# Will this change to a Trainium2 kernel pass its check?

The kernel runs 3 model parts in a row (ditl, santa, persimmon) on the 8 cores of one Trainium2 chip. It is written with Tile and Bass and kept as a source tree under src/, which a build step joins into one file. The check builds it, runs it in the instruction-level simulator with the race detector on, and compares the outputs with a reference. The source before the change passes.

## The change

~~~diff
--- a/src/common/norm.py
+++ b/src/common/norm.py
@@ -1,7 +1,7 @@
 from src.common.types import ADD, BF16, MUL, POW, SUB
 def stats(nc, s, x, work, i):
     return s.dve.up(nc.vector.bn_stats(out=work[:, 6 * i : 6 * i + 6], in_=x))
-def normalise(nc, s, out, x, work, groups, eps, minus_half, rows=slice(0, 128), between=None):
+def normalise(nc, s, out, x, work, groups, eps, minus_half, rows=slice(0, 128)):
     w, at = work[rows], 6 * groups
     nc.vector.wait_ge(s.dve.sem, s.dve.n)
     n = s.dve.up(nc.vector.bn_aggr(out=w[:, at : at + 2], in_=w[:, :at]))
@@ -10,8 +10,6 @@
     nc.gpsimd.wait_ge(s.dve.sem, n)
     r = w[:, at + 3 : at + 4]
     n = s.pool.up(nc.gpsimd.tensor_tensor(out=r, in0=w[:, at + 2 : at + 3], in1=minus_half[rows], op=POW))
-    if between:
-        between()
     nc.vector.wait_ge(s.pool.sem, n)
     return [s.dve.up(nc.vector.tensor_scalar(out=out[:, i * 512 : (i + 1) * 512], in0=part, scalar1=w[:, at : at + 1], scalar2=r, op0=SUB, op1=MUL))
             for i, part in enumerate(x)]
--- a/src/ditl/attention.py
+++ b/src/ditl/attention.py
@@ -2,7 +2,7 @@
 from src.common.section import section
 from src.common.types import BF16, MUL
 from src.ditl import config as cfg
-from src.ditl import qkv
+from src.ditl import mod, qkv
 def unit(env, m, g, h):
     nc, c, index = env.nc, env.consts, 2 * g + h
     lo, free = 64 * h, 64 - 64 * h
@@ -50,7 +50,12 @@
 def run(env, m):
     c = env.consts
     with section(env, "a_attention") as s:
-        Pipeline(env, s, cfg.SCALE).run([unit(env, m, g, h) for g in range(2) for h in range(2)], lambda: qkv.last(env, m, s))
+        ps, late = env.arena.bank(7), []
+        early = {
+            (0, 2): lambda: late.append(mod.partial(env, m, s, 1, ps[:, 264:296], ps[:, 296:424])) or next(late[0]),
+            (0, 4): lambda: next(late[0], None),
+        }
+        Pipeline(env, s, cfg.SCALE).run([unit(env, m, g, h) for g in range(2) for h in range(2)], lambda: qkv.last(env, m, s), early)
         s.free(s.pe, m.q, m.k, m.v, m.pt, m.mw, m.mixq, c.ident, *env.arena.banks(*range(8)))
         s.free(s.dve, m.q, m.mw, m.rec, m.mixq, c.blocks, *env.arena.banks(*range(8)))
         s.free(s.act, m.pt, *env.arena.banks(*range(8)))
--- a/src/ditl/layer.py
+++ b/src/ditl/layer.py
@@ -19,7 +19,6 @@
     for name in ("b_mod", "b_up"):
         pack.load(nc.sync, name, env.ins["ditl_" + name])
     bias.load(nc.sync, m.brow, [env.ins[name][:] for name in ("ditl_b_o", "ditl_b_down")])
-    weights.mod(env, 1)
     return pack
 def attention_half(env):
     nc, tc = env.nc, env.tc
@@ -39,17 +38,17 @@
         qkv.fold(env, m, 1)
         pack.turn(nc, env.arena.bank(7), c.ident)
         pack.out(nc, m.bmod[:], "b_mod", "b_up")
-        mod.compute(env, m, 1, 0)
-        exchange.gather(cc, 3, m.z1[:], m.part1[:], "R i f -> S R (i f)")
-        warm.up(env, 5, 7, 1)
+        warm.up(env, 8, 7)
         qkv.first(env, m)
         consts.build_sums(env)
         qkv.second(env, m)
         env.stream.hold()
+        weights.mod(env, 1)
         weights.out(env)
         weights.up(env, range(0, 8))
         mod.load_gates(env, m)
         attention.run(env, m)
+        exchange.gather(cc, 3, m.z1[:], m.part1[:], "R i f -> S R (i f)")
         for g, mix in enumerate((m.mix0, m.mix1)):
             exchange.scatter(cc, 4, m.mixes[:, :, g, :], mix[:], "R p (S i) -> S p R i", wait=g == 1, acquire=m.mixes[:])
         mod.columns(env, m, 1)
--- a/src/ditl/ln.py
+++ b/src/ditl/ln.py
@@ -8,17 +8,17 @@
     with section(env, "a_ln1") as s:
         for i in range(2):
             norm.stats(nc, s, m.x[:, i * 512 : (i + 1) * 512], m.work, i)
-        part = mod.partial(env, m, s, 0)
-        ready = norm.normalise(nc, s, m.xn[:], norm.chunks(m.x), m.work, 2, cfg.EPS, c.minus_half, between=lambda: next(part))[-1]
-        next(part, None)
+        ready = norm.normalise(nc, s, m.xn[:], norm.chunks(m.x), m.work, 2, cfg.EPS, c.minus_half)[-1]
+        for _ in mod.partial(env, m, s, 0, a.bank(0), a.bank(1)[:, 0:128]):
+            pass
         one, two = norm.turn(nc, s, norm.places(env, 2, 8), [m.xn[:, k:1024:8] for k in range(8)], c.ident[:], [ready] * 2)
         for i, (eng, up, n, lo, hi, copy) in enumerate(((nc.vector, s.dve, one, 0, 5, nc.vector.tensor_copy), (nc.scalar, s.act, two, 5, 8, nc.scalar.copy))):
             eng.wait_ge(s.pe.sem, n)
             src = a.bank(2 + i).bitcast(BF16)[:, 0 : (hi - lo) * 128].rearrange("p (k g i) -> p g k i", k=hi - lo, g=2)
             up.up(copy(m.xt[:, :, lo:hi, :], src))
-        s.free(s.dve, m.x, m.xn, m.work, m.xt, c.minus_half, *a.banks(2))
+        s.free(s.dve, m.x, m.xn, m.work, m.xt, c.minus_half, *a.banks(0, 2))
         s.free(s.act, m.xt, *a.banks(2))
-        s.free(s.pe, c.ident, m.xn, *a.banks(2))
+        s.free(s.pe, c.ident, m.xn, *a.banks(0, 2))
         s.free(s.pool, m.work, c.minus_half)
 def second(env, m, s):
     nc, c = env.nc, env.consts
--- a/src/ditl/mod.py
+++ b/src/ditl/mod.py
@@ -16,23 +16,19 @@
     nc.vector.tensor_tensor(out=m.srow[:], in0=m.th[:], in1=m.cond[:], op=MUL)
     nc.tensor.matmul(ps, m.srow[:], c.ones[0:1, 0:1], start=True, stop=True)
     nc.vector.tensor_copy(m.sc[:], ps)
-def partial(env, m, s, part):
+def partial(env, m, s, part, ps, t):
     nc, c, n, w = env.nc, env.consts, TILES[part], env.stream.get(f"a_mod{part}")
-    ps, t, rows = env.arena.bank(0), env.arena.bank(1), (m.part0, m.part1)[part]
+    rows = (m.part0, m.part1)[part]
     for i in range(n):
         last = nc.tensor.matmul(ps[:, i : i + 1], w[:, i * 128 : (i + 1) * 128], m.sc[:], start=True, stop=True)
     nc.vector.wait_ge(s.pe.sem, s.pe.up(last))
     nc.tensor.wait_ge(s.dve.sem, s.dve.up(nc.vector.tensor_copy(m.own[:, 0:n], ps[:, 0:n])))
-    k = s.pe.up(nc.tensor.transpose(t[0:n, 0:128], m.own[:, 0:n], c.ident32[:]))
-    s.free(s.pe, w, m.sc, m.own, c.ident32, *env.arena.banks(0))
+    k = s.pe.up(nc.tensor.transpose(t[0:n], m.own[:, 0:n], c.ident32[:]))
+    s.free(s.pe, w, m.sc, m.own, c.ident32)
     yield
     nc.vector.wait_ge(s.pe.sem, k)
-    s.dve.up(nc.vector.tensor_copy(rows[:], t[0:n, 0:128]))
-    s.free(s.dve, m.own, rows, *env.arena.banks(0))
-def compute(env, m, part, which):
-    with section(env, f"a_mod{part}", which) as s:
-        for _ in partial(env, m, s, part):
-            pass
+    s.dve.up(nc.vector.tensor_copy(rows[:], t[0:n]))
+    s.free(s.dve, m.own, rows)
 def first_columns(env, m, s, ps):
     nc, c = env.nc, env.consts
     for h in range(2):
--- a/src/ditl/pipeline.py
+++ b/src/ditl/pipeline.py
@@ -38,7 +38,7 @@
             nc.vector.wait_ge(s.pe.sem, s.pe.up(last))
             unit.norm(s, self.out(k))
             self.late = (unit, self.out(k), s.dve.n) if unit.after else None
-    def run(self, units, early):
+    def run(self, units, early, steps):
         nc, s = self.nc, self.s
         for step in range(8):
             self.score(units, 0, step)
@@ -63,6 +63,8 @@
                 if before:
                     self.weigh(units, *before)
                 before = (k, j, self.freed[b])
+                if (k, j) in steps:
+                    steps[k, j]()
                 if j == 2 and self.late:
                     late, bank, count = self.late
                     late.after(s, bank, count)
~~~

## Review

The diff moves weights.mod(env, 1) from the load section of src/ditl/layer.py to after env.stream.hold(), and mod.partial for part 1 now reads its weights inside attention.run. Where are a_mod1, the stream's get and hold, and part1 and own set or used across src?

~~~text
$ grep -rnE 'a_mod|weights\.|stream\.|part1|m\.own|arena\.bank\(7\)|arena\.bank\(|banks\(' src
src/ditl/layer.py:14:    weights.mod(env, 0)
src/ditl/layer.py:15:    weights.qkv(env)
src/ditl/layer.py:22:    weights.mod(env, 1)
src/ditl/layer.py:40:        pack.turn(nc, env.arena.bank(7), c.ident)
src/ditl/layer.py:43:        exchange.gather(cc, 3, m.z1[:], m.part1[:], "R i f -> S R (i f)")
src/ditl/layer.py:48:        env.stream.hold()
src/ditl/layer.py:49:        weights.out(env)
src/ditl/layer.py:50:        weights.up(env, range(0, 8))
src/ditl/layer.py:64:    env.stream.hold()
src/ditl/layer.py:65:    santa_weights.projections(env)
src/ditl/layer.py:66:    weights.down(env, range(0, 2))
src/ditl/layer.py:69:    weights.down(env, range(2, 8))
src/ditl/plan.py:17:    "part1": ([32, 128], BF16, A + 9 * KB + 544),
src/ditl/mod.py:13:    nc, c, ps = env.nc, env.consts, env.arena.bank(1)[:, 0:1]
src/ditl/mod.py:20:    nc, c, n, w = env.nc, env.consts, TILES[part], env.stream.get(f"a_mod{part}")
src/ditl/mod.py:21:    ps, t, rows = env.arena.bank(0), env.arena.bank(1), (m.part0, m.part1)[part]
src/ditl/mod.py:25:    nc.tensor.wait_ge(s.dve.sem, s.dve.up(nc.vector.tensor_copy(m.own[:, 0:n], ps[:, 0:n])))
src/ditl/mod.py:26:    k = s.pe.up(nc.tensor.transpose(t[0:n, 0:128], m.own[:, 0:n], c.ident32[:]))
src/ditl/mod.py:27:    s.free(s.pe, w, m.sc, m.own, c.ident32, *env.arena.banks(0))
src/ditl/mod.py:31:    s.free(s.dve, m.own, rows, *env.arena.banks(0))
src/ditl/mod.py:33:    with section(env, f"a_mod{part}", which) as s:
src/ditl/mod.py:46:    ps, first = env.arena.bank(0), 16
src/ditl/mod.py:55:        s.free(s.pe, z, c.ones, *env.arena.banks(0))
src/ditl/mod.py:56:        s.free(s.dve, m.cols, m.bmod, *env.arena.banks(0))
src/ditl/mod.py:67:        s.free(s.pe, m.z1, m.bgate, c.ones, *a.banks(4, 5))
src/ditl/mod.py:68:        s.free(s.act, out, *a.banks(4, 5))
src/ditl/ln.py:19:        s.free(s.dve, m.x, m.xn, m.work, m.xt, c.minus_half, *a.banks(2))
src/ditl/ln.py:20:        s.free(s.act, m.xt, *a.banks(2))
src/ditl/ln.py:21:        s.free(s.pe, c.ident, m.xn, *a.banks(2))
src/ditl/attention.py:54:        s.free(s.pe, m.q, m.k, m.v, m.pt, m.mw, m.mixq, c.ident, *env.arena.banks(*range(8)))
src/ditl/attention.py:55:        s.free(s.dve, m.q, m.mw, m.rec, m.mixq, c.blocks, *env.arena.banks(*range(8)))
src/ditl/attention.py:56:        s.free(s.act, m.pt, *env.arena.banks(*range(8)))
src/ditl/weights.py:4:    env.stream.load(f"a_mod{part}", [128, cols.stop - cols.start], lambda t: [(t[:], env.ins["ditl_w_mod"][:, cols])], slot=part)
src/ditl/weights.py:7:        env.stream.load(f"a_{name}{j}", [128, 4, 1024], lambda t, j=j: [(t[:], tiled(env.ins[f"ditl_w_{name}"], 4 * j, 4))], slot=slots[j])
src/ditl/weights.py:9:    env.stream.load("a_qkv", [128, 3, 8, 128], lambda t: [(t[:, i], env.ins[f"ditl_w_{n}"].rearrange("(p k) c -> p k c", k=8)) for i, n in enumerate("qkv")], slot=2)
src/ditl/weights.py:15:        env.stream.load(f"a_up{j}", [128, 8, 512], lambda t, part=part: [(t[:], tiled(env.ins["ditl_w_up"], 0, 8, part))], slot=(10, 11, 0, 1, 2, 3, 4, 5)[j])
src/ditl/ffn.py:11:            ps, w = a.bank(4 + j % 4), env.stream.get(f"a_up{j}")
src/ditl/ffn.py:23:        s.free(s.pe, m.h2, *a.banks(4, 5, 6, 7))
src/ditl/ffn.py:24:        s.free(s.act, m.hid, m.bmod, *a.banks(4, 5, 6, 7))
src/ditl/ffn.py:32:            w = env.stream.get(f"a_down{k // 4}")
(159 lines in all)
~~~

The result places ditl's stream loads in src/ditl/weights.py lines 4 to 15, with a_mod in slot=part, and ditl's part1 in src/ditl/plan.py line 17, with uses in src/ditl/layer.py line 43 and src/ditl/mod.py line 21. In src/ditl/weights.py, which slots do mod(1), out, up and qkv take, and does any other load that now precedes or follows the moved one share slot 1?

~~~text
$ cat -n src/ditl/weights.py | sed -n '1,40p'
1	from src.common.weights import tiled
2	def mod(env, part):
3	    cols = (slice(0, 2048), slice(2048, 6144))[part]
4	    env.stream.load(f"a_mod{part}", [128, cols.stop - cols.start], lambda t: [(t[:], env.ins["ditl_w_mod"][:, cols])], slot=part)
5	def rows(env, name, slots, js=None):
6	    for j in js if js is not None else range(len(slots)):
7	        env.stream.load(f"a_{name}{j}", [128, 4, 1024], lambda t, j=j: [(t[:], tiled(env.ins[f"ditl_w_{name}"], 4 * j, 4))], slot=slots[j])
8	def qkv(env):
9	    env.stream.load("a_qkv", [128, 3, 8, 128], lambda t: [(t[:, i], env.ins[f"ditl_w_{n}"].rearrange("(p k) c -> p k c", k=8)) for i, n in enumerate("qkv")], slot=2)
10	def out(env):
11	    rows(env, "o", (8, 9))
12	def up(env, js):
13	    for j in js:
14	        part = (512 * j, 512 * j + 512)
15	        env.stream.load(f"a_up{j}", [128, 8, 512], lambda t, part=part: [(t[:], tiled(env.ins["ditl_w_up"], 0, 8, part))], slot=(10, 11, 0, 1, 2, 3, 4, 5)[j])
16	def down(env, js):
17	    rows(env, "down", (6, 7, 10, 11, 0, 1, 2, 3), js)
~~~

The first result shows env.stream.load, get and hold in use, but not the file that defines them. Which file under src defines hold, load and get, and which lines set the slots?

~~~text
$ grep -rnE 'def |slot|queue|hold' src/common
src/common/tokens.py:3:def own_rows(x, pid):
src/common/tokens.py:5:def all_rows(out):
src/common/norm.py:2:def stats(nc, s, x, work, i):
src/common/norm.py:4:def normalise(nc, s, out, x, work, groups, eps, minus_half, rows=slice(0, 128), between=None):
src/common/norm.py:18:def chunks(x):
src/common/norm.py:20:def places(env, first, n):
src/common/norm.py:22:def turn(nc, s, banks, cols, ident, ready):
src/common/warm.py:2:def one(env, bank):
src/common/warm.py:5:def up(env, n, bank, which=0):
src/common/bias.py:1:def load(eng, rows, vectors):
src/common/bias.py:4:def start(nc, bank, ones, rows, i, cols, stop=False):
src/common/section.py:4:    def __init__(self, sem):
src/common/section.py:6:    def up(self, inst, by=1):
src/common/section.py:11:    def __init__(self, sems, done):
src/common/section.py:15:    def free(self, count, *tensors, at=None):
src/common/section.py:18:def section(env, name, which=0):
src/common/arena.py:5:    def __init__(self, nc, stack):
src/common/arena.py:12:    def place(self, name, shape, dtype, at):
src/common/arena.py:18:    def table(self, layer, rows):
src/common/arena.py:23:    def bank(self, i, n=1):
src/common/arena.py:25:    def banks(self, *which):
src/common/groups.py:2:    def __init__(self, env, s, banks):
src/common/groups.py:5:    def run(self, matmuls, *outs):
src/common/stream.py:7:    def __init__(self, env):
src/common/stream.py:9:        self.sems = [env.tc.alloc_semaphore(f"slot{i}") for i in range(SLOTS + 3)]
src/common/stream.py:12:    def hold(self):
src/common/stream.py:14:    def pause(self):
src/common/stream.py:20:    def go(self, engine):
src/common/stream.py:23:    def load(self, name, shape, srcs, slot):
src/common/stream.py:24:        at = RING + slot * SLOT if slot < SLOTS else CACHE + (slot - SLOTS) * SLOT
src/common/stream.py:26:        parts, done, sem = srcs(t), {}, self.sems[slot]
src/common/stream.py:36:    def get(self, name):
src/common/consts.py:22:def build(env):
src/common/consts.py:32:def build_rest(env):
src/common/consts.py:43:def ready_pool(env, rows=slice(0, P)):
src/common/consts.py:46:def build_sums(env):
src/common/columns.py:3:    def __init__(self, rows):
src/common/columns.py:5:    def load(self, eng, name, vector):
src/common/columns.py:10:    def turn(self, nc, bank, ident):
src/common/columns.py:13:    def out(self, nc, dst, first, last):
(59 lines in all)
~~~

Slots are explicit: src/ditl/weights.py lines 4 and 15 put a_mod1 and a_up3 both in slot 1, and src/common/stream.py lines 9 to 36 define hold, load and get. From those definitions, which engine issues a load, what does it wait for before overwriting a slot, and what do hold, pause and go add?

~~~text
$ cat -n src/common/stream.py | sed -n '1,50p'
1	from src.common.types import BF16, KB
2	SLOT = 8 * KB
3	SLOTS = 12
4	RING = 104 * KB
5	CACHE = 80 * KB
6	class Stream:
7	    def __init__(self, env):
8	        self.env, self.loads = env, {}
9	        self.sems = [env.tc.alloc_semaphore(f"slot{i}") for i in range(SLOTS + 3)]
10	        self.gate, self.held, self.opened, self.passed = env.tc.alloc_semaphore("gate"), 0, 0, 0
11	        self.paused = env.tc.alloc_semaphore("paused")
12	    def hold(self):
13	        self.held += 1
14	    def pause(self):
15	        self.held += 1
16	        self.passed = self.held
17	        with self.env.tc.tile_critical(name="pause", done={(self.paused, 1): []}):
18	            self.env.nc.sync.wait_ge(self.gate, self.held)
19	            self.env.nc.sync.nop().then_inc(self.paused, 1)
20	    def go(self, engine):
21	        self.opened += 1
22	        engine.nop().then_inc(self.gate, 1)
23	    def load(self, name, shape, srcs, slot):
24	        at = RING + slot * SLOT if slot < SLOTS else CACHE + (slot - SLOTS) * SLOT
25	        t = self.env.arena.place(f"w_{name}", shape, BF16, at)
26	        parts, done, sem = srcs(t), {}, self.sems[slot]
27	        with self.env.tc.tile_critical(name=f"load_{name}", done=done):
28	            if self.passed < self.held:
29	                self.passed = self.held
30	                self.env.nc.sync.wait_ge(self.gate, self.held)
31	            for view, src in parts:
32	                self.env.nc.sync.dma_start(out=view, in_=src).then_inc(sem, 16)
33	            done[(sem, 16 * len(parts))] = [t[:]]
34	        self.loads[name] = t
35	        return t
36	    def get(self, name):
37	        return self.loads[name]
~~~

Lines 28 to 32 of src/common/stream.py make the sync engine wait on gate once after each hold, so the moved a_mod1 load is the first one behind the layer.py line 48 hold. Which lines call go or pause, and where is a section opened, on the list for the whole of src?

~~~text
$ grep -rnE '\.go\(|\.hold\(|\.pause\(|section\(|tile_critical|gate\b' src
src/ditl/layer.py:48:        env.stream.hold()
src/ditl/layer.py:56:        mod.gate(env, m, 0, 0)
src/ditl/layer.py:61:    mod.gate(env, m, 1, 0)
src/ditl/layer.py:64:    env.stream.hold()
src/ditl/plan.py:46:    "bgate": ([1, 2, 1024], BF16, A + 96 * KB),
src/ditl/mod.py:11:        env.nc.sync.dma_start(out=m.bgate[:, g, :], in_=env.ins["ditl_b_mod"][first : first + 1024].unsqueeze(0))
src/ditl/mod.py:33:    with section(env, f"a_mod{part}", which) as s:
src/ditl/mod.py:47:    with section(env, "a_columns1", which) as s:
src/ditl/mod.py:57:def gate(env, m, g, which):
src/ditl/mod.py:60:    with section(env, f"a_gate{g}", which) as s:
src/ditl/mod.py:64:            n = s.pe.up(nc.tensor.matmul(bank, c.ones[0:1, :], m.bgate[:, g, half * 512 : (half + 1) * 512], start=False, stop=True))
src/ditl/mod.py:67:        s.free(s.pe, m.z1, m.bgate, c.ones, *a.banks(4, 5))
src/ditl/ln.py:8:    with section(env, "a_ln1") as s:
src/ditl/attention.py:52:    with section(env, "a_attention") as s:
src/ditl/ffn.py:8:    with section(env, "a_up") as s:
src/ditl/ffn.py:28:    with section(env, "a_down", 1) as s:
src/ditl/qkv.py:16:    with section(env, "a_fold", which) as s:
src/ditl/qkv.py:51:                self.env.stream.go(nc.tensor)
src/ditl/qkv.py:76:    with section(env, "a_qkv0", 0) as s:
src/ditl/qkv.py:84:    with section(env, "a_qkv1", 1) as s:
src/ditl/out.py:5:def residual(env, m, s, out, x, nb, bank, gate):
src/ditl/out.py:8:    n = s.dve.up(nc.vector.tensor_tensor(out=m.tmp[:, cols], in0=bank, in1=gate[:, cols], op=MUL))
src/ditl/out.py:16:    with section(env, "a_out", 1) as s:
src/ditl/out.py:24:                env.stream.go(nc.tensor)
src/ditl/out.py:31:    with section(env, "a_ln2", 1) as s:
src/ditl/pipeline.py:26:            self.read[i % 2] = self.maxed = s.dve.up(nc.vector.tensor_reduce(out=dst, in_=src, axis=AX, op=MAX, negate=True))
src/common/warm.py:7:    with section(env, "warm", which) as s:
src/common/section.py:18:def section(env, name, which=0):
src/common/section.py:21:    with env.tc.tile_critical(name=name, done=done):
src/common/stream.py:10:        self.gate, self.held, self.opened, self.passed = env.tc.alloc_semaphore("gate"), 0, 0, 0
src/common/stream.py:17:        with self.env.tc.tile_critical(name="pause", done={(self.paused, 1): []}):
src/common/stream.py:18:            self.env.nc.sync.wait_ge(self.gate, self.held)
src/common/stream.py:22:        engine.nop().then_inc(self.gate, 1)
src/common/stream.py:27:        with self.env.tc.tile_critical(name=f"load_{name}", done=done):
src/common/stream.py:30:                self.env.nc.sync.wait_ge(self.gate, self.held)
src/santa/layer.py:27:        env.stream.hold()
src/santa/layer.py:32:        env.stream.hold()
src/santa/layer.py:66:    stream.hold()
src/santa/layer.py:72:            stream.pause()
src/santa/layer.py:78:            stream.pause()
(77 lines in all)
~~~

The gate that holds a_mod1 is opened at src/ditl/qkv.py line 51 on nc.tensor, and the attention section passes qkv.last into Pipeline.run. Does that go come from a section before a_attention, or from code inside it that a wait for a_mod1 could precede, and which banks does qkv.last use?

~~~text
$ cat -n src/ditl/qkv.py | sed -n '28,105p'
28	        nc.tensor.wait_ge(s.dve.sem, ready)
29	        for i in (Q, K):
30	            col = ps[:, 16 + i : 17 + i]
31	            for k in range(8):
32	                nc.tensor.matmul(col, w[:, i, k, :], m.sh[:, k : k + 1], start=k == 0, stop=False)
33	            nc.tensor.matmul(col, m.b3[0:1, i, :], c.ones[0:1, 0:1], start=False, stop=True)
34	        row = ps[0:1, 128:256]
35	        for k in range(8):
36	            nc.tensor.matmul(row, m.sh[:, k : k + 1], w[:, V, k, :], start=k == 0, stop=False)
37	        nc.vector.wait_ge(s.pe.sem, s.pe.up(nc.tensor.matmul(row, c.ones[0:1, 0:1], m.b3[0:1, V, :], start=False, stop=True)))
38	        s.dve.up(nc.vector.tensor_copy(m.qkb[:], ps[:, 16:18]))
39	        s.dve.up(nc.vector.tensor_copy(m.vrow[:], row))
40	        s.free(s.pe, w, m.z0, m.sh, m.b3, c.ones, *a.banks(6))
41	        s.free(s.dve, w, m.sh, m.cols, m.bm1, m.wf, m.qkb, m.vrow, *a.banks(6))
42	        s.free(s.act, w, m.cols, m.wf)
43	class Half:
44	    def __init__(self, env, m, s, g):
45	        self.env, self.m, self.s, self.g, self.nc, self.xs = env, m, s, g, env.nc, (m.xs0, m.xs1)[g]
46	    def turned(self, i, b, engines, go=False):
47	        nc, m, s, ps = self.nc, self.m, self.s, self.env.arena.bank(b)
48	        for k in range(8):
49	            last = nc.tensor.matmul(ps, m.wf[:, i, k, :], self.xs[:, :, k, :], start=k == 0, stop=k == 7)
50	            if go and k == 0:
51	                self.env.stream.go(nc.tensor)
52	        n = s.pe.up(last)
53	        for h, eng in enumerate(engines):
54	            rows = slice(64 * h, 64 * h + 64)
55	            out, src, bias = (m.q, m.k)[i][rows, h, self.g].rearrange("p r i -> p (r i)"), ps[rows], m.qkb[rows, i : i + 1]
56	            eng.wait_ge(s.pe.sem, n)
57	            if eng is nc.vector:
58	                s.dve.up(nc.vector.tensor_scalar_add(out, src, bias))
59	            else:
60	                s.act.up(nc.scalar.activation(out, src, ACT.Identity, bias=bias))
61	    def values(self, b):
62	        nc, m, s, c, ps = self.nc, self.m, self.s, self.env.consts, self.env.arena.bank(b)
63	        nc.tensor.matmul(ps.rearrange("p (j f) -> p j f", j=4), c.ones[0:1, :], m.vrow[:].unsqueeze(1).broadcast_to([1, 4, 128]), start=True, stop=False, skip_group_check=True)
64	        for j in range(4):
65	            for k in range(8):
66	                for r in range(2):
67	                    last = nc.tensor.matmul(ps[64 * r : 64 * r + 64, 128 * j : 128 * j + 128], self.xs[:, 2 * j + r, k, :], m.wf[:, V, k, :], start=False, stop=k == 7, skip_group_check=True)
68	        nc.scalar.wait_ge(s.pe.sem, s.pe.up(last))
69	        s.act.up(nc.scalar.copy(m.v[:, 4 * self.g : 4 * self.g + 4, :, 0:64], ps.rearrange("p (j h f) -> p j h f", j=4, h=2)))
70	def free(env, m, s, xs, banks, *turned):
71	    s.free(s.pe, m.wf, xs, m.vrow, env.consts.ones, *env.arena.banks(*banks))
72	    s.free(s.dve, m.qkb, *turned, *env.arena.banks(*banks))
73	    s.free(s.act, m.qkb, m.v, *turned, *env.arena.banks(*banks))
74	def first(env, m):
75	    nc = env.nc
76	    with section(env, "a_qkv0", 0) as s:
77	        half = Half(env, m, s, 0)
78	        half.turned(K, 0, (nc.vector, nc.scalar))
79	        half.turned(Q, 1, (nc.vector, nc.scalar))
80	        half.values(4)
81	        free(env, m, s, m.xs0, (0, 4), m.q, m.k)
82	def second(env, m):
83	    nc = env.nc
84	    with section(env, "a_qkv1", 1) as s:
85	        half = Half(env, m, s, 1)
86	        half.turned(K, 5, (nc.vector, nc.scalar), go=True)
87	        half.values(6)
88	        free(env, m, s, m.xs1, (5, 6), m.k)
89	def last(env, m, s):
90	    half = Half(env, m, s, 1)
91	    half.turned(Q, 7, (env.nc.scalar, env.nc.scalar))
92	    s.free(s.pe, m.wf, m.xs1)
93	    s.free(s.act, m.qkb)
~~~

The go at src/ditl/qkv.py line 51 lies in section a_qkv1, ahead of a_attention, and lines 49 and 91 show qkv.last filling all of bank 7 with scalar reads. In src/ditl/pipeline.py, when does the early call run, what else lies in bank 7 around (0, 2) and (0, 4), and which waits order them against columns 264 to 424?

~~~text
$ cat -n src/ditl/pipeline.py | sed -n '1,80p'
1	from src.common.types import ACT, AX, BF16, MAX
2	TURNED = slice(448, 512)
3	class Unit:
4	    def __init__(self, scores, maxima, turn, shift, keys, weigh, norm, after=None):
5	        self.scores, self.maxima, self.turn, self.shift = scores, maxima, turn, shift
6	        self.keys, self.weigh, self.norm, self.after = keys, weigh, norm, after
7	class Pipeline:
8	    def __init__(self, env, s, scale):
9	        self.env, self.nc, self.s, self.scale = env, env.nc, s, scale
10	        self.read, self.freed = [0, 0], [0, 0]
11	        self.tiles = self.copied = 0
12	        self.late = None
13	    def out(self, k):
14	        return self.env.arena.bank(6 + k % 2)
15	    def score(self, units, k, step):
16	        if k >= len(units):
17	            return
18	        nc, s, unit, i = self.nc, self.s, units[k], step // 2
19	        pair = self.env.arena.bank(2 * (i % 2), 2)
20	        if step % 2 == 0:
21	            nc.tensor.wait_ge(s.dve.sem, self.read[i % 2])
22	        last = unit.scores[i](pair, step % 2)
23	        if step % 2:
24	            nc.vector.wait_ge(s.pe.sem, s.pe.up(last))
25	            src, dst = unit.maxima[i](pair)
26	            self.read[i % 2] = self.maxed = s.dve.up(nc.vector.tensor_reduce(out=dst, in_=src, axis=AX, op=MAX, negate=True))
27	    def turn(self, unit, k):
28	        nc, s, t = self.nc, self.s, self.out(k)[:, TURNED].bitcast(BF16)
29	        nc.tensor.wait_ge(s.dve.sem, self.maxed)
30	        nc.tensor.wait_ge(s.act.sem, self.copied)
31	        nc.vector.wait_ge(s.pe.sem, s.pe.up(unit.turn(t)))
32	        self.ready = s.dve.up(unit.shift(t))
33	    def weigh(self, units, k, j, n):
34	        nc, s, unit = self.nc, self.s, units[k]
35	        nc.tensor.wait_ge(s.act.sem, n)
36	        last = unit.weigh(j, self.out(k))
37	        if j == 7:
38	            nc.vector.wait_ge(s.pe.sem, s.pe.up(last))
39	            unit.norm(s, self.out(k))
40	            self.late = (unit, self.out(k), s.dve.n) if unit.after else None
41	    def run(self, units, early):
42	        nc, s = self.nc, self.s
43	        for step in range(8):
44	            self.score(units, 0, step)
45	            if step == 3:
46	                early()
47	        self.turn(units[0], 0)
48	        for step in range(2):
49	            self.score(units, 1, step)
50	        before = None
51	        for k, unit in enumerate(units):
52	            nc.tensor.wait_ge(s.dve.sem, self.ready)
53	            for j in range(8):
54	                b = self.tiles % 2
55	                self.tiles += 1
56	                nc.tensor.wait_ge(s.act.sem, self.freed[b])
57	                last, src, dst = unit.keys[j](self.env.arena.bank(4 + b))
58	                nc.scalar.wait_ge(s.pe.sem, s.pe.up(last))
59	                self.freed[b] = s.act.up(nc.scalar.activation(dst, src, ACT.Exp, scale=self.scale))
60	                if j == 7 and k + 1 < len(units):
61	                    self.turn(units[k + 1], k + 1)
62	                self.score(units, k + 1 + (j > 5), (j + 2) % 8)
63	                if before:
64	                    self.weigh(units, *before)
65	                before = (k, j, self.freed[b])
66	                if j == 2 and self.late:
67	                    late, bank, count = self.late
68	                    late.after(s, bank, count)
69	                    self.late, self.copied = None, s.act.n
70	        self.weigh(units, *before)
71	        late, bank, count = self.late
72	        late.after(s, bank, count)
~~~

Lines 43 to 69 of src/ditl/pipeline.py put early after score step 3 of unit 0 and ahead of its turn and keys, bank 7 next with turn at (0, 7) behind self.maxed, so the column order looks serial. The patch leaves warm.up with its default which=0 directly before a_qkv0 with 0; how does section.py pick and count the semaphores?

~~~text
$ grep -rnE '.*' src/common/section.py
1:from contextlib import contextmanager
2:ENGINES = ("pe", "act", "dve", "pool", "sp")
3:class Count:
4:    def __init__(self, sem):
5:        self.sem, self.n = sem, 0
6:    def up(self, inst, by=1):
7:        inst.then_inc(self.sem, by)
8:        self.n += by
9:        return self.n
10:class Section:
11:    def __init__(self, sems, done):
12:        self.done = done
13:        for name, sem in zip(ENGINES, sems):
14:            setattr(self, name, Count(sem))
15:    def free(self, count, *tensors, at=None):
16:        self.done.setdefault((count.sem, count.n if at is None else at), []).extend(t[:] for t in tensors)
17:@contextmanager
18:def section(env, name, which=0):
19:    done = {}
20:    s = Section(env.sems[which], done)
21:    with env.tc.tile_critical(name=name, done=done):
22:        yield s
23:        for e in ENGINES:
24:            c = getattr(s, e)
25:            if c.n:
26:                done.setdefault((c.sem, c.n), [])
~~~

src/common/section.py lines 12 to 26 restart counts at zero on env.sems[which], and done is keyed with setdefault, so a repeated which depends on what tile_critical does. First the placements: in src/ditl/plan.py, which tiles share bytes with part1, own, sc and slot 1 (RING plus 8 KB), given that all four now live into attention?

~~~text
$ cat -n src/ditl/plan.py | sed -n '1,75p'
1	from src.common.types import BF16, F32, KB
2	A = 4 * KB
3	TABLE = {
4	    "x": ([128, 1024], BF16, A),
5	    "x1": ([128, 1024], F32, A + 2 * KB),
6	    "xn": ([128, 1024], BF16, A + 6 * KB),
7	    "work": ([128, 64], F32, A + 8 * KB),
8	    "own": ([128, 32], F32, A + 8 * KB + 256),
9	    "cond": ([1, 128], BF16, A + 40 * KB),
10	    "th": ([1, 128], F32, A + 41 * KB),
11	    "srow": ([1, 128], BF16, A + 42 * KB),
12	    "sc": ([128, 1], BF16, A + 8 * KB + 448),
13	    "cols": ([128, 48], F32, A + 8 * KB + 480),
14	    "bmod": ([128, 80], F32, A + 8 * KB + 672),
15	    "rows": ([80, 128], BF16, A + 9 * KB + 32),
16	    "part0": ([16, 128], BF16, A + 9 * KB + 288),
17	    "part1": ([32, 128], BF16, A + 9 * KB + 544),
18	    "y": ([128, 1024], BF16, A + 10 * KB),
19	    "pt": ([128, 2, 8, 512], BF16, A + 12 * KB),
20	    "xs0": ([128, 8, 8, 64], BF16, A + 12 * KB),
21	    "xs1": ([128, 8, 8, 64], BF16, A + 20 * KB),
22	    "hid": ([128, 32, 128], BF16, A + 28 * KB),
23	    "wf": ([128, 3, 8, 128], BF16, A + 28 * KB),
24	    "xt": ([128, 2, 8, 64], BF16, A + 34 * KB),
25	    "sh": ([128, 8], BF16, A + 36 * KB),
26	    "bm1": ([128, 2, 8], BF16, A + 36 * KB + 32),
27	    "qkb": ([128, 2], F32, A + 36 * KB + 64),
28	    "b3": ([1, 3, 128], BF16, A + 36 * KB + 128),
29	    "vrow": ([1, 128], BF16, A + 36 * KB + 896),
30	    "brow": ([128, 1024], BF16, A + 76 * KB),
31	    "q": ([128, 2, 2, 8, 64], BF16, A + 44 * KB),
32	    "k": ([128, 2, 2, 8, 64], BF16, A + 48 * KB),
33	    "v": ([128, 8, 2, 65], BF16, A + 52 * KB),
34	    "mw": ([128, 4, 128], BF16, A + 54 * KB + 256),
35	    "mixq": ([128, 8, 128], BF16, A + 55 * KB + 256),
36	    "rec": ([128, 4, 4], F32, A + 57 * KB + 256),
37	    "mix0": ([128, 512], BF16, A + 58 * KB),
38	    "mix1": ([128, 512], BF16, A + 59 * KB),
39	    "mixes": ([128, 8, 2, 64], BF16, A + 60 * KB),
40	    "h2": ([128, 8, 128], BF16, A + 62 * KB),
41	    "gate0": ([128, 1024], F32, A + 68 * KB),
42	    "gate1": ([128, 1024], F32, A + 72 * KB),
43	    "tmp": ([128, 1024], F32, A + 80 * KB),
44	    "z0": ([8, 2048], BF16, A + 84 * KB),
45	    "z1": ([8, 4096], BF16, A + 88 * KB),
46	    "bgate": ([1, 2, 1024], BF16, A + 96 * KB),
47	}
~~~

src/ditl/plan.py keeps own, sc and part1 on bytes of their own, and bgate ends at 4 + 96 + 4 = 104 KB, where RING begins. But weights.up places a_up3 on slot 1 before attention.run reads a_mod1. In src/common/arena.py, does place release the older tile, or make the newer load wait for its reader?

~~~text
$ cat -n src/common/arena.py | sed -n '1,40p'
1	from src.common.types import F32, KB, P
2	SLAB = 207 * KB
3	BANK = 512
4	class Arena:
5	    def __init__(self, nc, stack):
6	        self.nc = nc
7	        self.base = -(-nc.sbuf_base // 32) * 32
8	        self.slab = stack.enter_context(nc.sbuf_tensor("slab", [P, SLAB // 4], F32))
9	        assert nc.sbuf_base == self.base + SLAB
10	        pairs = [nc.alloc_psum_tensor(f"pair{i}", [P, 2, BANK], F32) for i in range(2)]
11	        self.psum = [pairs[0], pairs[0], pairs[1], pairs[1], *(nc.alloc_psum_tensor(f"bank{i}", [P, 1, BANK], F32) for i in range(4, 8))]
12	    def place(self, name, shape, dtype, at):
13	        size = 4 if dtype == F32 else 2
14	        for d in shape[1:]:
15	            size *= d
16	        assert at % 32 == 0 and at + size <= SLAB, (name, at, size)
17	        return self.nc.alloc_sbuf_tensor_at(name, list(shape), dtype, offset=self.base + at)
18	    def table(self, layer, rows):
19	        out = Table()
20	        for name, (shape, dtype, at) in rows.items():
21	            setattr(out, name, self.place(f"{layer}_{name}", shape, dtype, at))
22	        return out
23	    def bank(self, i, n=1):
24	        return self.psum[i][:, :, :] if n == 2 else self.psum[i][:, i % 2 if i < 4 else 0, :]
25	    def banks(self, *which):
26	        return list({id(self.psum[i]): self.psum[i] for i in which}.values())
27	class Table:
28	    pass
~~~

Place in src/common/arena.py lines 12 to 17 only makes a tensor at a fixed offset. In lib/concourse, where does tile_critical derive its waits, by bytes or by tensor name, and what becomes of a done semaphore that is used again?

~~~text
$ grep -rnE 'tile_critical|critical.*(sem|clear|overlap|done)|def .*(overlap|critical)|alloc_sbuf_tensor_at|stale|now another|owner' lib/concourse
(library or docs, not printed)
~~~

The grep pointed to lib/concourse/tile_rust.pyi, with tile_critical at line 849, but did not show how it derives waits. In lines 840 to 919 of that file, is a body ordered by bytes in program order, as would put a_up3 ahead of attention's read of a_mod1, and what becomes of a done semaphore that is used again?

~~~text
$ cat -n lib/concourse/tile_rust.pyi | sed -n '840,919p'
(library or docs, not printed)
~~~

The stub lines 849 to 855 show only the signature of tile_critical; byte ordering and reuse of a done semaphore stay unseen, so consecutive use of which=0 by warm and a_qkv0 stays open. The a_up3 load remains ahead of the a_mod1 reader on one slot. What does the check of the changed kernel report?

## Verdict

1. The change moves the a_mod1 load behind hold, and its reader, mod.partial part 1, from before qkv.first into attention.run.
2. Slot 1 decides. weights.py lines 4 and 15 give a_mod1 and a_up3 slot 1; stream.py line 24 puts both at 104 + 8 = 112 KB, and each takes 4096 BF16 columns, 8 KB. Before, mod.compute stood ahead of weights.up. Now the order is mod load, up loads, attention.run. arena.py lines 12-17 only place tensors at offsets, and stream.py lines 27-33 hold no wait for a later reader. a_up3 likely overwrites a_mod1, and PE then reads another tensor's bytes.
3. Gate: qkv.py line 51 opens it in a_qkv1, ahead of attention, so the gate does not block attention.
4. Bank 7: qkv.last runs after score step 3 of unit 0, ahead of its keys; the weigh wait on act (pipeline.py line 35) precedes (0, 2), and the wait on self.maxed (line 29) follows the DVE copy of (0, 4). Closed.
5. plan.py lines 8, 12 and 17 give own, sc and part1 bytes that no other tile in the table shares. Closed there.
6. Open: warm and a_qkv0 use which=0 in succession, both loads of slot 1 share one semaphore, the collective order of gather 3 was not read, and the Tile ordering rule was not seen. They weigh less than item 2.

Forecast: bad read.

## The check

~~~text
tile_stack_ditl_santa_persimmon.py: 50 modules, 1801 lines
E   concourse.bass_interp.WorkerFailure: Worker process crashed during simulation: 1 (exit code 1), 2 (exit code 1), 3 (exit code 1), 4 (exit code 1), 5 (exit code 1), 6 (exit code 1), 7 (exit code 1), 8 (exit code 1)
E   Worker 1 raised RuntimeError: Attempt to read data for sbuf tensor timed_kernel/w_a_mod1_556 (id: 68) accessed memory that's potentially conflicting with
E     - timed_kernel/w_a_up3_587 (debug: Some(OpDebugInfo(OpDebugInfoData { op_name: None, tensorizer_id: None, filename: Some("tile_stack_ditl_santa_persimmon.py"), lineno: Some(35), bass_funcname: Some("common_arena__Arena.place"), kernel_name: Some("test_tile_stack_ditl_santa_persimmon:timed_kernel"), 
E    [len(self.mem_ids) = 195]
E   caused by RuntimeError: in instruction I-688: OpDebugInfo(OpDebugInfoData { op_name: None, tensorizer_id: None, filename: Some("tile_stack_ditl_santa_persimmon.py"), lineno: Some(371), bass_funcname: Some("ditl_mod__partial"), kernel_name: Some("test_tile_stack_ditl_santa_persimmon:timed_kernel"), 
E   (The other workers' errors are in this exception's `raised`, and on stderr.)
1 failed
~~~

## Finding the cause

The run confirmed that mod.partial reads w_a_mod1 where w_a_up3 now lies, which the verdict weighed most. One possible cure is a slot that no other load fills between the hold and the reader. In src/ditl/layer.py, now the changed file, which loads come before and after attention.run, and where do weights.down and santa_weights.projections stand?

~~~text
$ cat -n src/ditl/layer.py | sed -n '1,75p'
1	from src.common import bias, columns, consts, exchange, tokens, warm
2	from src.common.types import ACT, ALL
3	from src.ditl import attention, ffn, ln, mod, out, plan, qkv, weights
4	from src.santa import weights as santa_weights
5	def start(env):
6	    nc, m = env.nc, env.ditl
7	    nc.scalar.preload_act_table(ACT.Tanh)
8	    runs = tokens.own_rows(env.ins["ditl_x"], env.pid)
9	    for i, eng in ((2, nc.scalar), (0, nc.sync), (1, nc.scalar), (3, nc.sync)):
10	        p, n, rows = runs[i]
11	        eng.dma_start(out=m.x[p : p + n, :], in_=rows)
12	        if i == 2:
13	            mod.load(env, m)
14	    weights.mod(env, 0)
15	    weights.qkv(env)
16	    mod.load_first(env, m)
17	    qkv.load(env, m)
18	    pack = columns.Pack(m.rows)
19	    for name in ("b_mod", "b_up"):
20	        pack.load(nc.sync, name, env.ins["ditl_" + name])
21	    bias.load(nc.sync, m.brow, [env.ins[name][:] for name in ("ditl_b_o", "ditl_b_down")])
22	    return pack
23	def attention_half(env):
24	    nc, tc = env.nc, env.tc
25	    m = env.ditl = env.arena.table("a", plan.TABLE)
26	    nc.vector.memset(m.v[:], 1.0)
27	    landing = [m.z0[:], m.z1[:], m.xs0[:], m.xs1[:], m.mixes[:]]
28	    with tc.collective(replica_groups=ALL, shared_outs=landing, sems=5) as cc:
29	        pack = start(env)
30	        c = consts.build(env)
31	        mod.silu(env, m)
32	        ln.first(env, m)
33	        exchange.gather(cc, 0, m.z0[:], m.part0[:], "R i f -> S R (i f)")
34	        for g, xs in enumerate((m.xs0, m.xs1)):
35	            exchange.gather(cc, 1 + g, xs[:], m.xt[:, g], "R p k i -> S p R k i")
36	        consts.build_rest(env)
37	        qkv.prepare(env, m)
38	        qkv.fold(env, m, 1)
39	        pack.turn(nc, env.arena.bank(7), c.ident)
40	        pack.out(nc, m.bmod[:], "b_mod", "b_up")
41	        warm.up(env, 8, 7)
42	        qkv.first(env, m)
43	        consts.build_sums(env)
44	        qkv.second(env, m)
45	        env.stream.hold()
46	        weights.mod(env, 1)
47	        weights.out(env)
48	        weights.up(env, range(0, 8))
49	        mod.load_gates(env, m)
50	        attention.run(env, m)
51	        exchange.gather(cc, 3, m.z1[:], m.part1[:], "R i f -> S R (i f)")
52	        for g, mix in enumerate((m.mix0, m.mix1)):
53	            exchange.scatter(cc, 4, m.mixes[:, :, g, :], mix[:], "R p (S i) -> S p R i", wait=g == 1, acquire=m.mixes[:])
54	        mod.columns(env, m, 1)
55	        mod.gate(env, m, 0, 0)
56	        warm.up(env, 8, 7)
57	def feed_forward_half(env, load_next):
58	    m = env.ditl
59	    out.run(env, m)
60	    mod.gate(env, m, 1, 0)
61	    warm.up(env, 5, 7)
62	    out.norm_second(env, m)
63	    env.stream.hold()
64	    santa_weights.projections(env)
65	    weights.down(env, range(0, 2))
66	    load_next(env)
67	    ffn.up(env, m)
68	    weights.down(env, range(2, 8))
69	    ffn.down(env, m)
70	def finish(env, cc, slot):
71	    m = env.ditl
72	    exchange.to_core_0(env, cc, slot, [env.y0_all[r] for r in range(8)], m.y[:], env.y0_all[:, :, :])
73	def store(env, parts):
74	    if not parts:
75	        return
~~~

After line 46 the eight a_up loads precede attention.run, and weights.down waits until line 65; slots 6 and 7 are absent from the lines of out, up and qkv. Over all of src, which other loads give slot 6 or 7, and which tables or constants place tiles at 104 KB or above?

~~~text
$ grep -rnE 'slot=|slots|stream\.load|rows\(env|RING|CACHE|\.place\(|1[0-9][0-9] \* KB|KB \* 1[0-9][0-9]|^[A-Z]+ = .*KB' src
src/ditl/layer.py:8:    runs = tokens.own_rows(env.ins["ditl_x"], env.pid)
src/ditl/layer.py:77:        for p, n, rows in (tokens.all_rows(env.outs[0])[i] for i in parts):
src/ditl/plan.py:2:A = 4 * KB
src/ditl/weights.py:4:    env.stream.load(f"a_mod{part}", [128, cols.stop - cols.start], lambda t: [(t[:], env.ins["ditl_w_mod"][:, cols])], slot=part)
src/ditl/weights.py:5:def rows(env, name, slots, js=None):
src/ditl/weights.py:6:    for j in js if js is not None else range(len(slots)):
src/ditl/weights.py:7:        env.stream.load(f"a_{name}{j}", [128, 4, 1024], lambda t, j=j: [(t[:], tiled(env.ins[f"ditl_w_{name}"], 4 * j, 4))], slot=slots[j])
src/ditl/weights.py:9:    env.stream.load("a_qkv", [128, 3, 8, 128], lambda t: [(t[:, i], env.ins[f"ditl_w_{n}"].rearrange("(p k) c -> p k c", k=8)) for i, n in enumerate("qkv")], slot=2)
src/ditl/weights.py:11:    rows(env, "o", (8, 9))
src/ditl/weights.py:15:        env.stream.load(f"a_up{j}", [128, 8, 512], lambda t, part=part: [(t[:], tiled(env.ins["ditl_w_up"], 0, 8, part))], slot=(10, 11, 0, 1, 2, 3, 4, 5)[j])
src/ditl/weights.py:17:    rows(env, "down", (6, 7, 10, 11, 0, 1, 2, 3), js)
src/common/arena.py:2:SLAB = 207 * KB
src/common/arena.py:21:            setattr(out, name, self.place(f"{layer}_{name}", shape, dtype, at))
src/common/stream.py:2:SLOT = 8 * KB
src/common/stream.py:4:RING = 104 * KB
src/common/stream.py:5:CACHE = 80 * KB
src/common/stream.py:24:        at = RING + slot * SLOT if slot < SLOTS else CACHE + (slot - SLOTS) * SLOT
src/common/stream.py:25:        t = self.env.arena.place(f"w_{name}", shape, BF16, at)
src/santa/plan.py:2:A = 4 * KB
src/santa/plan.py:3:T = A + 196 * KB
src/santa/weights.py:3:    ins, load, shape = env.ins, env.stream.load, dict(p=128, k=8)
src/santa/weights.py:4:    load("b_kv", [128, 2, 2, 8, 128], lambda t: [(t[:, i], ins[n].rearrange("(h p k) c -> p h k c", **shape)) for i, n in enumerate(("santa_w_k", "santa_w_v"))], slot=8)
src/santa/weights.py:5:    load("b_q", [128, 2, 8, 256], lambda t: [(t[:], ins["santa_w_q"].rearrange("(h p k) c -> p h k c", **shape))], slot=9)
src/santa/weights.py:8:        env.stream.load(f"b_o{j}", [128, 2, 2048], lambda t, j=j: [(t[:], tiled(env.ins["santa_w_o"], 2 * j, 2))], slot=4 + j)
src/santa/weights.py:11:        env.stream.load(f"b_up{j}", [128, 4, 1024], lambda t, j=j: [(t[:], tiled(env.ins["santa_w_up"], 4 * j, 4))], slot=j)
src/santa/weights.py:14:        env.stream.load(f"b_down{j}", [128, 2, 2048], lambda t, j=j: [(t[:], tiled(env.ins["santa_w_down"], 2 * j, 2))], slot=4 + j)
src/persimmon/layer.py:33:    turns.place(env, m)
src/persimmon/plan.py:2:A = 4 * KB
src/persimmon/plan.py:3:T = A + 196 * KB
src/persimmon/weights.py:4:        env.stream.load(f"c_k{j}", [128, 8, 512], lambda t, j=j: [(t[:], w[:, 8 * j : 8 * j + 8, :])], slot=12 + j)
src/persimmon/weights.py:8:        env.stream.load(f"c_v{j}", [128, 8, 512], lambda t, j=j: [(t[:], w[:, 8 * j : 8 * j + 8, :])], slot=8 + j)
src/persimmon/weights.py:11:    env.stream.load(f"c_w{n}", [128, 16, 256], lambda t: [(t[:], env.ins[f"persimmon_w_{n}"].rearrange("(p k) c -> p k c", k=16))], slot=9 + i)
src/persimmon/weights.py:13:    env.stream.load("c_o", [128, 16, 256], lambda t: [(t[:], env.ins["persimmon_w_o"].rearrange("(k p) c -> p k c", p=128))], slot=11)
~~~

In src the slot lines give 6 to a_down0 (weights.py line 17) and to santa loads through slot=4 + j; no ditl load before line 65 names it. In the top file src/main.py, do the santa loads run only after the ditl attention half?

~~~text
$ grep -rnE 'attention_half|feed_forward_half|load_next|layer\.|consts\.|import|Stream\(|sems' src/main.py
1:from contextlib import ExitStack
2:from concourse import mybir
3:from src.common.arena import Arena
4:from src.common.env import Env
5:from src.common.stream import Stream
6:from src import schedule
23:        env.stream = Stream(env)
~~~

src/main.py imports src.schedule and builds the stream at line 23, but those lines do not show the layer order. In src, where is attention_half called, what runs around it, and where do the santa functions start?

~~~text
$ grep -rnE '.*' src/schedule.py
1:from src.ditl import layer as ditl
2:from src.persimmon import layer as persimmon
3:from src.santa import layer as santa
4:def run(env):
5:    ditl.attention_half(env)
6:    ditl.feed_forward_half(env, santa.load)
7:    santa.early(env)
8:    santa.attention_half(env)
9:    santa.block_1(env)
10:    santa.block_0(env)
~~~

src/schedule.py lines 5 to 7 run ditl.attention_half first, then ditl.feed_forward_half with santa.load as its load_next, and the rest later, so slot 6 is first loaded after attention there. The constants are the other table that lives through attention: in src/common/consts.py, do their offsets stay clear of slot 6, at 104 + 6 * 8 = 152 KB to 160 KB?

~~~text
$ cat -n src/common/consts.py | sed -n '1,60p'
1	from concourse import mybir
2	from src.common.types import ADD, AX, BF16, F32, P, POW
3	TABLE = {
4	    "ident": ([P, P], BF16, 0),
5	    "ones": ([P, P], BF16, 256),
6	    "blocks": ([P, 4, P], BF16, 512),
7	    "causal": ([P, P], BF16, 1536),
8	    "causal_t": ([P, P], BF16, 1792),
9	    "ident32": ([P, P], F32, 2048),
10	    "ones32": ([P, P], F32, 2560),
11	    "minus_half": ([P, 1], F32, 3072),
12	    "sixteen": ([P, 16], F32, 3104),
13	    "fold": ([P, 3, 48], BF16, 3168),
14	    "eight": ([P, 8], F32, 3456),
15	    "first8": ([P, 8], BF16, 3488),
16	    "stack": ([P, 64], BF16, 3520),
17	    "pairs": ([48, 24], F32, 3648),
18	    "unused": ([P, 1], F32, 3776),
19	    "parity": ([48, 2], F32, 3744),
20	}
21	NEG = -(2.0**100)
22	def build(env):
23	    nc, c = env.nc, env.arena.table("const", TABLE)
24	    env.consts = c
25	    pick, eq = nc.gpsimd.affine_select, mybir.AluOpType.is_equal
26	    nc.gpsimd.memset(c.ones32[:], 1.0)
27	    pick(out=c.ident32[:], in_=c.ones32[:], pattern=[[-1, P]], compare_op=eq, fill=0.0, base=0, channel_multiplier=1)
28	    nc.gpsimd.memset(c.ones[:], 1.0)
29	    pick(out=c.ident[:], in_=c.ones[:], pattern=[[-1, P]], compare_op=eq, fill=0.0, base=0, channel_multiplier=1)
30	    nc.gpsimd.memset(c.minus_half[:], -0.5)
31	    return c
32	def build_rest(env):
33	    nc, c = env.nc, env.consts
34	    pick, eq, ge = nc.gpsimd.affine_select, mybir.AluOpType.is_equal, mybir.AluOpType.is_ge
35	    for b in range(4):
36	        for lo in (0, 64):
37	            pick(out=c.blocks[lo : lo + 64, b, :], in_=c.ones[lo : lo + 64, :], pattern=[[0, P]], compare_op=eq, fill=0.0, base=-b, channel_multiplier=1)
38	    for mask, step in ((c.causal, 1), (c.causal_t, -1)):
39	        nc.gpsimd.memset(mask[:], 0.0)
40	        pick(out=mask[:], in_=mask[:], pattern=[[step, P]], compare_op=ge, fill=NEG, base=0, channel_multiplier=-step)
41	    nc.gpsimd.memset(c.fold[:], 0.0)
42	    ready_pool(env)
43	def ready_pool(env, rows=slice(0, P)):
44	    c = env.consts
45	    env.nc.gpsimd.tensor_tensor(out=c.unused[rows], in0=c.ones32[rows, 0:1], in1=c.minus_half[rows], op=POW)
46	def build_sums(env):
47	    nc, c = env.nc, env.consts
48	    add = lambda out, in_: nc.vector.tensor_reduce(out=out, in_=in_, axis=AX, op=ADD)
49	    add(c.sixteen[:], c.ident32[:].rearrange("p (r i) -> p i r", i=16))
50	    for t in range(3):
51	        nc.vector.tensor_copy(c.fold[:, t, 16 * t : 16 * t + 16], c.sixteen[:])
52	    add(c.eight[:], c.ident32[:].rearrange("p (r i) -> p r i", i=16))
53	    nc.vector.tensor_copy(c.first8[:], c.ident[:, 0:128:16])
54	    for lo in (0, 64):
55	        nc.vector.tensor_copy(c.stack[lo : lo + 64, :], c.ident[lo : lo + 64, lo : lo + 64])
56	    add(c.pairs[:], c.ident32[0:48, 0:48].rearrange("p (g b) -> p g b", b=2))
57	    add(c.parity[:], c.ident32[0:48, 0:48].rearrange("p (g b) -> p b g", b=2))
~~~

The constants end below 4 KB (parity and unused start at 3744 and 3776), clear of slot 6 at 152 KB, and the ditl table ends at 104 KB. Slot 6 is therefore free of loads from the hold to line 65 of layer.py. Does the kernel pass with a_mod1 in slot 6?

The message names a read of w_a_mod1 in ditl mod.partial that finds the bytes of w_a_up3. src/ditl/weights.py line 4 puts a_mod1 in slot 1, and line 15 gives slot 1 to a_up3 as well; src/common/stream.py line 24 makes both start at 104 + 8 = 112 KB. In src/ditl/layer.py the order is now weights.mod(env, 1) at line 46, weights.up at line 48, attention.run at line 50. The change moved the reader into attention.run, after weights.up, so the load of a_up3 comes before the matmuls on a_mod1. Before the change, mod.compute stood ahead of weights.up. Slot 6 has its first listed ditl load, a_down0, at line 65, after attention.

~~~diff
--- a/src/ditl/weights.py
+++ b/src/ditl/weights.py
@@ -1,7 +1,7 @@
 from src.common.weights import tiled
 def mod(env, part):
     cols = (slice(0, 2048), slice(2048, 6144))[part]
-    env.stream.load(f"a_mod{part}", [128, cols.stop - cols.start], lambda t: [(t[:], env.ins["ditl_w_mod"][:, cols])], slot=part)
+    env.stream.load(f"a_mod{part}", [128, cols.stop - cols.start], lambda t: [(t[:], env.ins["ditl_w_mod"][:, cols])], slot=(0, 6)[part])
 def rows(env, name, slots, js=None):
     for j in js if js is not None else range(len(slots)):
         env.stream.load(f"a_{name}{j}", [128, 4, 1024], lambda t, j=j: [(t[:], tiled(env.ins[f"ditl_w_{name}"], 4 * j, 4))], slot=slots[j])
~~~

The conflict between w_a_mod1 and w_a_up3 should go away, since a_mod1 then lies at 152 KB until attention has read it. The kernel likely passes; what remains open is the moved gather 3 and the two successive sections with which=0.

~~~text
tile_stack_ditl_santa_persimmon.py: 50 modules, 1801 lines
Relative error of output 0 in the simulator: 2.409e-03
Relative error of output 1 in the simulator: 4.772e-03
Relative error of output 2 in the simulator: 5.071e-03
1 passed
~~~

## Why

The change moves the read of a_mod1, in mod.partial of src/ditl/mod.py, into attention.run, at line 50 of the changed src/ditl/layer.py. There weights.up, at line 48, loads a_up3 earlier in the source. src/ditl/weights.py gave both tiles slot 1, which src/common/stream.py starts at 112 KB, and each fills its 8 KB. The failing run named a read of w_a_mod1, in mod.partial, as potentially conflicting with w_a_up3. With slot 6 for a_mod1 as the one edit, the kernel passed. To carry away: with a_mod1 and a_up3 in one slot, the kernel passed when the reader of a_mod1 stood before the a_up3 load in the source and failed when it stood after; with a_mod1 in slot 6, whose next load in the source follows that reader, it passed.

Read before the verdict: src/ditl/weights.py:1-40, src/common/stream.py:1-50, src/ditl/qkv.py:28-105, src/ditl/pipeline.py:1-80, src/ditl/plan.py:1-75, src/common/arena.py:1-40, lib/concourse/tile_rust.pyi:840-919.
